# Will this change to a Trainium2 kernel pass its check?

The kernel runs 3 model parts in a row (dinov, qwen, clip) on the 8 cores of one Trainium2 chip. It is written with Tile and Bass and kept as a source tree under src/, which a build step joins into one file. The check builds it, runs it in the instruction-level simulator with the race detector on, and compares the outputs with a reference. The source before the change passes.

## The change

~~~diff
--- a/src/qwen/plan.py
+++ b/src/qwen/plan.py
@@ -23,6 +23,7 @@
     at = p.row(at, "down:passes", orecv=(960, 2), wo0=9216, wo1=9216)
     at = p.row(at, "passes:last", wd0=6912, wd1=6912, wd2=6912, wd3=6912)
     p.row(at, "second", nrm_e=1920)
+    p.row(at + 2560, "down:second", steps=2560)
     p.row(p.row(at, "chains:passes", sm=(2560, 2)), "second:passes", osend=(960, 2), h2=(960, 2))
     p.row(at, "last:tail", rows=(1024, 8))
     p.row(
--- a/src/qwen/qkv.py
+++ b/src/qwen/qkv.py
@@ -2,7 +2,7 @@
 from src.common.names import ALU, BF16, F32, P
 from src.qwen.config import CT, E, HQ, KT, PT
 WAIT_KV = 7000
-FIRST_KV = (5000, 9500)
+FIRST_KV = (8000, 9500)
 def kv_slots(k, ch):
     span = slice(ch * CT + PT, (ch + 1) * CT)
     return [k.kT[:, span], k.vT[:, span]]
--- a/src/qwen/stages.py
+++ b/src/qwen/stages.py
@@ -32,7 +32,10 @@
     if l == 0:
         yield from residual(k, ch)
     k.drv.spawn(queries(k, l, ch), rank=0 if l == ch == 0 else 1)
-    if l == 0 and ch:
+    if l == ch == 0:
+        yield Need("qT", 0, 0, 1)
+        start.masks(k)
+    elif l == 0:
         yield Need("settled")
     yield from attention(k, l, ch)
     yield from project(k, l, ch)
--- a/src/qwen/start.py
+++ b/src/qwen/start.py
@@ -80,9 +80,8 @@
     yield 200, 0
     gain_columns(k)
     yield 100, 0
-    masks(k)
 def count_up(k):
-    k.steps = k.tile("sq", [RP, 2, CORES, OT], F32, "steps")
+    k.steps = k.tile("steps", [RP, 2, CORES, OT], F32)
     k.nc.gpsimd.iota(
         k.steps[:, 0], pattern=[[0, CORES], [1, OT]], base=0, channel_multiplier=0, allow_small_or_imprecise_dtypes=True
     )
~~~

## Review

The change adds one row at offset at plus 2560 in plan.py. What does the plan place there, and which bounds and spans does each row name?

~~~text
$ cat -n src/qwen/plan.py | sed -n '1,70p'
1	from src.common.arena import Plan
2	def plan(before):
3	    p = Plan("qwen", before)
4	    at = p.row(
5	        "kept", "down:passes", mask=3200, kT=1280, vT=1280, v=1280, prm=192, gpk=32, rope=640, pos=64, prows=256
6	    )
7	    at = p.row(at, "down:tail", x0=1920, x1=1920)
8	    p.row(at, "second:passes", r0=(32, 2), inv=(160, 2))
9	    p.row("small", "second:passes", rstd=(160, 2), rcol=(32, 2), rdiag=(160, 2))
10	    p.row("early", "passes:last", wgate1=6144, wup1=6144)
11	    p.row("queue", "gates2:passes", wk=3072, wv=3072, wq=(4608, 4))
12	    p.row("wq", "down:last", _=18432, wgate0=6144, wup0=6144)
13	    at = p.row("late", "passes:last", hid=5760)
14	    at = p.row(at, "passes:tail", ysend=(2560, 2), ysum=2560)
15	    at = p.row(at, "passes:last", th=(1280, 2))
16	    at = p.row(at, "last:tail", xb=(320, 4))
17	    p.row(at, "chains:passes", pT=4800, p=(1280, 2), nrm=1920, mix=(960, 2))
18	    p.row(
19	        "dinov.y.end", "second:passes", qT=(960, 2), h1=(1920, 2), ropea3=960, ropeb3=960, ropea1=320, ropeb1=320,
20	        top=(32, 4),
21	    )
22	    at = p.row("wide", "down:last", h2all=(7680, 2))
23	    at = p.row(at, "down:passes", orecv=(960, 2), wo0=9216, wo1=9216)
24	    at = p.row(at, "passes:last", wd0=6912, wd1=6912, wd2=6912, wd3=6912)
25	    p.row(at, "second", nrm_e=1920)
26	    p.row(p.row(at, "chains:passes", sm=(2560, 2)), "second:passes", osend=(960, 2), h2=(960, 2))
27	    p.row(at, "last:tail", rows=(1024, 8))
28	    p.row(
29	        "wd0", "down:chains", xin0=3072, xin1=3072, sq=3072, cs=1024, brow=2048, tab=(960, 2), sm_e=(1280, 4),
30	        pT_e=4800, p_e=(640, 4), mix_e=960,
31	    )
32	    at = p.row("right", "passes:last", wgate2=6144, wup2=6144, wgate3=6144, wup3=6144, wgate4=2304, wup4=2304)
33	    p.row(at, "passes:tail", yrecv=7680)
34	    p.banks(0, "second:passes", s=2)
35	    p.banks(2, "second", e=(1, 3))
36	    p.banks(2, "chains:last", f=(1, 4))
37	    p.banks(6, "chains:passes", m=(1, 2))
38	    p.banks(7, "last:tail", o=1)
39	    return p
~~~

The change makes the first chunk wait for qT and then call start.masks. How does stages.py order the chunks?

~~~text
$ cat -n src/qwen/stages.py | sed -n '1,80p'
1	from src.common.driver import Need, PeDriver, after
2	from src.common.exchange import Block
3	from src.common.matmul import warm
4	from src.common.names import BF16, CORES, ENG, P
5	from src.common.rows import Handover
6	from src.common.sync import follow
7	from src.qwen import loads, start
8	from src.qwen.attention import attention, project
9	from src.qwen.config import CHUNKS, KT, LAYERS, OT, Qwen
10	from src.qwen.ffn import BESIDE, down, finals, gate_up, solo_gate_up, y_landing
11	from src.qwen.norm import ffn_input, first_norm, later_norm, residual
12	from src.qwen.qkv import keys_values, kv_slots, queries
13	H2_WAIT = 1000
14	READS = 8
15	LAST_ROWS_WAIT = 5000
16	ROWS_WAIT = 3800
17	def chain_landing(k, l, ch, pair):
18	    n = k.split[ch] = 2 if l == ch == 0 else 1
19	    k.orecv[ch] = k.tile("orecv", [P, KT, OT], BF16, f"orecv{l}_{ch}")
20	    k.h2in[ch] = k.tile("h2all", [P, n, CORES, KT // n, OT], BF16, f"h2all{l}_{ch}")
21	    outs = [*kv_slots(k, ch), k.orecv[ch][:], *(k.h2in[ch][:, i] for i in range(n))]
22	    if pair:
23	        k.exchange.release(("h1", ch))
24	        k.h1in[ch] = k.tile("h1", [P, 2, KT, OT], BF16, f"h1_{l}_{ch}")
25	        outs.append(k.h1in[ch][:, 1])
26	    return Block(outs, 2 + n + pair, reads=READS)
27	def chain(k, l, ch):
28	    yield from (later_norm if l else first_norm)(k, l, ch)
29	    if l == 0 and ch:
30	        yield Need("alone")
31	    yield from keys_values(k, l, ch)
32	    if l == 0:
33	        yield from residual(k, ch)
34	    k.drv.spawn(queries(k, l, ch), rank=0 if l == ch == 0 else 1)
35	    if l == 0 and ch:
36	        yield Need("settled")
37	    yield from attention(k, l, ch)
38	    yield from project(k, l, ch)
39	    yield from ffn_input(k, l, ch, by_table=l == 0 and ch == 0)
40	    k.drv.post("sent", l, ch)
41	    k.drv.post("h2", l, ch, wait=H2_WAIT if l == ch == 0 else 6000)
42	def main(k):
43	    drv, link = k.drv, k.exchange.open
44	    steps = [(l, ch) for l in range(LAYERS) for ch in range(CHUNKS)]
45	    for i, (l, ch) in enumerate(steps):
46	        yield Need("h2", l, ch)
47	        if i == 0:
48	            yield Need("alone")
49	            k.early = False
50	            k.nc.scalar.preload_act_table_set("exp_and_others")
51	            drv.spawn(forward(k), rank=8, wait=3000)
52	        k.exchange.settle()
53	        solo = i + 1 == len(steps)
54	        yield from (solo_gate_up if solo else gate_up)(k, l, ch)
55	        if i == 0:
56	            yield Need("sent", 0, 1)
57	            yield Need("forwarded")
58	            k.inbound.image.land()
59	            link(y_landing(k, l, ch))
60	        yield from down(k, l, ch, solo)
61	        if l + 1 < LAYERS:
62	            yield Need("h2", *steps[i + 1])
63	            link(chain_landing(k, l + 1, ch, pair=True) + y_landing(k, *steps[i + 1]))
64	            drv.spawn(after(("y", l, ch), chain(k, l + 1, ch)), rank=1)
65	        elif ch == 0:
66	            yield Need("h2", *steps[i + 1])
67	            k.outbound.open(y_landing(k, *steps[i + 1]) + k.more)
68	            k.stream.passed("last pass", None)
69	            drv.post("out link")
70	            drv.spawn(after(("first rows",), beside_last(k)), rank=1)
71	    for event in [("beside",), *(("left", CHUNKS - 1, i) for i in range(BESIDE))]:
72	        yield Need(*event)
73	def beside_last(k):
74	    yield from k.beside
75	    k.drv.post("beside")
76	def forward(k):
77	    yield Need("settled")
78	    for piece in k.inbound.image.pieces(4):
79	        piece()
80	        yield 0, 5000
~~~

The steps row begins 2560 bytes after the end of the wd0 to wd3 row, inside the span that sm=(2560, 2) takes on plan.py line 26; which phases overlap depends on the arena. How does the arena check rows?

~~~text
$ cat -n src/common/arena.py | sed -n '1,80p'
1	import math
2	from concourse import mybir
3	from src.common.names import F32, P
4	STAGES = (
5	    "ln1", "exact", "attend", "oproj", "gates", "gates2", "down",
6	    "second",
7	    "chains", "passes", "last",
8	    "tail",
9	    "start", "rest",
10	)
11	BANK_BYTES = 2048
12	SIZES = {
13	    "shared": 1600,
14	    "kept": 12544,
15	    "small": 1376,
16	    "early": 12288,
17	    "queue": 36864,
18	    "late": 38656,
19	    "wide": 72640,
20	    "right": 36864,
21	}
22	AREAS, END = {}, 0
23	for _name, _size in SIZES.items():
24	    AREAS[_name] = END
25	    END += _size
26	class Slot:
27	    def __init__(self, start, size, bufs, life):
28	        first, _, last = life.partition(":")
29	        self.start, self.size, self.bufs, self.end = start, size, bufs, start + size * bufs
30	        self.first, self.last = STAGES.index(first), STAGES.index(last or first)
31	    def meets(self, other):
32	        bytes_meet = self.start < other.end and other.start < self.end
33	        return bytes_meet and self.first <= other.last and other.first <= self.last
34	class Plan:
35	    def __init__(self, layer, before=()):
36	        self.layer, self.sbuf, self.psum = layer, {}, {}
37	        self.places = dict(AREAS)
38	        for plan in before:
39	            self.places |= {f"{plan.layer}.{name}": slot.start for name, slot in plan.sbuf.items()}
40	            self.places |= {f"{plan.layer}.{name}.end": slot.end for name, slot in plan.sbuf.items()}
41	    def row(self, at, life, **slots):
42	        return self._row(self.sbuf, self.places.get(at, at), life, slots)
43	    def banks(self, at, life, **slots):
44	        return self._row(self.psum, at, life, slots)
45	    def _row(self, space, at, life, slots):
46	        for name, size in slots.items():
47	            assert name not in space, f"{self.layer}: slot {name} is planned twice"
48	            size, bufs = size if isinstance(size, tuple) else (size, 1)
49	            slot = Slot(at, size, bufs, life)
50	            if name != "_":
51	                space[name] = slot
52	                self.places[name] = slot.start
53	            at = slot.end
54	        return at
55	def check(plans, space, end):
56	    slots = [(f"{p.layer}.{name}", s) for p in plans for name, s in getattr(p, space).items()]
57	    for i, (name, s) in enumerate(slots):
58	        assert s.end <= end, f"{space}: {name} ends at {s.end}, behind {end}"
59	        for other, o in slots[:i]:
60	            assert not s.meets(o), f"{space}: {name} ({s.start}-{s.end}) and {other} ({o.start}-{o.end}) meet"
61	class Tiles:
62	    def __init__(self, arena, plan):
63	        self.arena, self.plan = arena, plan
64	    def _tile(self, pool, space, unit, slot, shape, dtype, name):
65	        s = space[slot]
66	        size = math.prod(shape[1:]) * mybir.dt.size(dtype)
67	        assert shape[0] <= P and size <= s.size * unit, f"{self.plan.layer}.{slot}: {shape} needs {size} bytes"
68	        tag = f"{self.plan.layer}_{slot}"
69	        return pool.tile(shape, dtype, name=name or tag, tag=tag, bufs=s.bufs, offset=s.start * unit)
70	    def tile(self, slot, shape, dtype, name=None):
71	        return self._tile(self.arena.sbuf, self.plan.sbuf, 1, slot, shape, dtype, name)
72	    def bank(self, slot, shape, dtype, name=None):
73	        return self._tile(self.arena.psum, self.plan.psum, BANK_BYTES, slot, shape, dtype, name)
74	    def whole(self, slot, dtype=F32, name=None):
75	        return self.bank(slot, [P, BANK_BYTES // mybir.dt.size(dtype)], dtype, name)
76	class Arena:
77	    def __init__(self, tc, stack, plans):
78	        check(plans, "sbuf", END)
79	        check(plans, "psum", 8)
80	        self.sbuf = stack.enter_context(tc.sbuf_pool(name="sbuf", bufs=1, reuse_waits="tile"))
~~~

Plan line 26 places sm and then osend and h2 after it. What does start.py emit from tables through masks, and which shape does steps have?

~~~text
$ cat -n src/qwen/start.py | sed -n '78,125p'
78	def tables(k):
79	    rope_tables(k)
80	    yield 200, 0
81	    gain_columns(k)
82	    yield 100, 0
83	    masks(k)
84	def count_up(k):
85	    k.steps = k.tile("sq", [RP, 2, CORES, OT], F32, "steps")
86	    k.nc.gpsimd.iota(
87	        k.steps[:, 0], pattern=[[0, CORES], [1, OT]], base=0, channel_multiplier=0, allow_small_or_imprecise_dtypes=True
88	    )
89	def masks(k):
90	    nc, keys = k.nc, k.steps[:, 1]
91	    nc.vector.tensor_tensor(out=keys, in0=k.steps[:, 0], in1=spread(k.pos[:, RT:], 2, OT), op=ALU.add)
92	    for r in range(RT):
93	        write_mask(nc, k.mask[:, 1 + r, :], keys.rearrange("p b t -> p (b t)"), k.pos[:, r:r + 1], NEG)
~~~

The first chunk now waits for the qT need of part 1 before its masks. Who posts it and in which order are the queries of layer 0 run?

~~~text
$ cat -n src/qwen/qkv.py | sed -n '1,75p'
1	from src.common.matmul import copy_out, spread, sums
2	from src.common.names import ALU, BF16, F32, P
3	from src.qwen.config import CT, E, HQ, KT, PT
4	WAIT_KV = 7000
5	FIRST_KV = (5000, 9500)
6	def kv_slots(k, ch):
7	    span = slice(ch * CT + PT, (ch + 1) * CT)
8	    return [k.kT[:, span], k.vT[:, span]]
9	def kv_exchange(k, ch):
10	    own = slice(ch * CT, ch * CT + PT)
11	    slot = lambda s: slice(ch * CT + s * PT, ch * CT + (s + 1) * PT)
12	    moves = lambda rank: [(t[:, own], {rank ^ 2 * s: t[:, slot(s)]}) for s in (2, 3, 1) for t in (k.kT, k.vT)]
13	    k.exchange.post(moves, kv_slots(k, ch), kind=("kv", ch), sources=[k.kT[:, own], k.vT[:, own]])
14	def rope_into(k, out, src, tables, heads):
15	    nc = k.nc
16	    lo, hi = slice(0, E // 2), slice(E // 2, E)
17	    a, b = (k.tile(f"{n}{heads}", [P, heads, PT], F32) for n in ("ropea", "ropeb"))
18	    for to, of in ((lo, hi), (hi, lo)):
19	        nc.vector.tensor_tensor(out=b[to], in0=src[of], in1=spread(tables[of, 1], 1, heads), op=ALU.mult)
20	    nc.vector.tensor_tensor(out=a[:], in0=src, in1=spread(tables[:, 0], 1, heads), op=ALU.mult)
21	    nc.vector.tensor_tensor(out=out, in0=a[:], in1=b[:], op=ALU.add)
22	def keys_values(k, l, ch):
23	    nc, h1 = k.nc, k.h1[ch]
24	    ps = [k.room(f"ps_{what}{l}_{ch}", F32, l, ch)[:, :PT] for what in "kv"]
25	    own = slice(ch * CT, ch * CT + PT)
26	    if h1.finish:
27	        h1.finish()
28	        yield 500, 0
29	    for i, what in enumerate("kv"):
30	        w, = k.weights[what, l]
31	        sums(nc, ps[i], [(w[:, j, :], h1.at(j)) for j in range(KT)], last=False)
32	    for i, what in enumerate("kv"):
33	        sums(nc, ps[i], [h1.bias[what]], first=False)
34	    yield 1100, 0
35	    k.exchange.release(("kv", ch))
36	    rope_into(k, k.kT[:, own].unsqueeze(1), ps[0].unsqueeze(1), h1.tables, 1)
37	    if h1.rstd is None:
38	        copy_out(nc.scalar, k.vT[:, own], ps[1])
39	    else:
40	        nc.vector.tensor_tensor(out=k.vT[:, own], in0=ps[1], in1=h1.rstd, op=ALU.mult)
41	    kv_exchange(k, ch)
42	    k.drv.post("kv", l, ch, wait=WAIT_KV if l else FIRST_KV[ch])
43	def queries(k, l, ch):
44	    nc, w, h1 = k.nc, k.weights["q", l], k.h1[ch]
45	    qT = k.tile("qT", [P, HQ, PT], BF16, f"qT{l}_{ch}")
46	    k.qT[ch] = qT[:].rearrange("p h t -> p (h t)")
47	    for part in range(2):
48	        ps = k.room(f"ps_q{l}_{ch}_{part}", F32, l, ch)
49	        acc = lambda i: ps[:, i * PT:(i + 1) * PT]
50	        for half in range(2):
51	            for j in range(half * 6, half * 6 + 6):
52	                for i in range(3):
53	                    pair = (w[j // 3][:, j % 3, (3 * part + i) * E:(3 * part + i + 1) * E], h1.at(j))
54	                    mm, = sums(nc, acc(i), [pair], first=j == i == 0, last=False, skip_group_check=True)
55	                    if j % 6 == i == 0:
56	                        k.stream.passed(("q", l, ch, 2 * part + half), mm)
57	            yield 740, 0
58	        for i in range(3):
59	            sums(nc, acc(i), [h1.bias[f"q{part * 3 + i}"]], first=False, skip_group_check=True)
60	        src = ps[:, :3 * PT].rearrange("p (h t) -> p h t", t=PT)
61	        rope_into(k, qT[:, part * 3:part * 3 + 3], src, h1.tables, 3)
62	        k.drv.post("qT", l, ch, part, wait=120 + 1800)
63	        yield 120, 0
~~~

The mask is read by the scores of attention. Where does attention.py read k.mask, and does any read come before start.masks in its new place?

~~~text
$ cat -n src/qwen/attention.py | sed -n '1,80p'
1	from src.common.driver import Need
2	from src.common.matmul import copy_out, sums, turns
3	from src.common.names import ALU, BF16, F32, P
4	from src.common.softmax import ScoreTile, turned
5	from src.common.sync import apart
6	from src.qwen.config import CHUNKS, CT, E, HQ, KT, NEG, OT, PT, ROWS, RP, RT, SCALE, T
7	from src.qwen.stages import heat
8	WAIT_O = 6000
9	HEAT_TURN, HEAT_MIX = 3, 1
10	class Softmax:
11	    def __init__(self, k, l, ch):
12	        self.k, self.l, self.ch, self.n = k, l, ch, ch + 1
13	        self.keys = self.n * CT
14	        self.blocks = [(at, min(P, self.keys - at)) for at in range(0, self.keys, P)]
15	        self.full = sum(size == P for at, size in self.blocks)
16	        self.first = l == ch == 0
17	        self.pT = k.tile(k.slot("pT", l, ch), [P, T // P, ROWS], BF16, f"pT{l}_{ch}")
18	        self.made, self.max_of, self.both = {}, {}, None
19	    def bank(self, r):
20	        k, name = self.k, f"ps_s{self.l}_{self.ch}_{r}"
21	        if self.first and r >= 2:
22	            return k.room(name, F32, self.l, self.ch).rearrange("p (o t) -> p o t", o=1)
23	        if self.n > 1 or r % 2 == 0:
24	            self.both = k.bank("s", [P, CHUNKS, 512], F32, name)
25	        return self.both if self.n > 1 else self.both[:, r % 2:r % 2 + 1]
26	    def score(self, r):
27	        k, nc, l, ch, n = self.k, self.k.nc, self.l, self.ch, self.n
28	        s, shared = self.bank(r), n == 1 and r % 2 and not (self.first and r >= 2)
29	        for c in range(n):
30	            pair = (k.qT[ch][:, r * RP:(r + 1) * RP], k.kT[:, c * CT:(c + 1) * CT])
31	            mm, = sums(nc, s[:RP, c, :CT], [pair])
32	        k.stream.passed(("s", l, ch, r), mm)
33	        mask = k.mask[:, 0:r + 2:r + 1, :] if n > 1 else k.mask[:, 1 + r:2 + r, :]
34	        room = 1 if self.first else CHUNKS
35	        sm = k.tile(k.slot("sm", l, ch), [RP, room, CT], F32, f"sm{l}_{ch}_{r}")
36	        top = k.tile("top", [RP, 4], F32, f"top{l}_{ch}_{r}")
37	        p = k.tile(k.slot("p", l, ch), [RP, room * CT], BF16, f"p{l}_{ch}_{r}")
38	        self.made[r] = made = ScoreTile(nc, sm[:, :n], p[:, :self.keys], top[:])
39	        if shared:
40	            apart(k.tc, mm, self.max_of[r - 1], "the two score tiles are on banks of their own")
41	        self.max_of[r] = made.negate([(slice(None), s[:RP, :n, :CT], mask)], SCALE, -2 * NEG)
42	        made.exponentiate()
43	    def normalize(self, r):
44	        self.made[r].invert()
45	        self.made[r].normalize(self.k.nc.vector)
46	    def turn(self, r):
47	        k, nc, full = self.k, self.k.nc, self.full
48	        view = k.room(f"ps_p{self.l}_{self.ch}_{r}", BF16, self.l, self.ch)[:].rearrange("p (b r) -> p b r", r=P)
49	        turned(nc, k.ident, view, self.made[r].probs, self.blocks)
50	        rows = slice(r * RP, (r + 1) * RP)
51	        engine = nc.vector if self.first and r >= 2 else nc.scalar
52	        copy_out(engine, self.pT[:, :full, rows], view[:, :full, :RP])
53	        for b, (at, size) in enumerate(self.blocks):
54	            if size < P:
55	                copy_out(engine, self.pT[:size, b, rows], view[:size, b, :RP])
56	def turn_values(k, l, ch, sx):
57	    nc, blocks, full = k.nc, sx.blocks, sx.full
58	    first = ch * (CT // P)
59	    ps = k.room(f"ps_vT{l}_{ch}", BF16, l, ch)
60	    for b, (at, size) in enumerate(blocks[first:]):
61	        turns(nc, k.ident, [(ps[:size, b * E:(b + 1) * E], k.vT[:, at:at + size])])
62	    def copy():
63	        whole = full - first
64	        copy_out(nc.vector, k.v[:, first:full].rearrange("p b e -> p (b e)"), ps[:, :whole * E])
65	        if blocks[-1][1] < P:
66	            size = blocks[-1][1]
67	            copy_out(nc.vector, k.v[:size, full], ps[:size, whole * E:(whole + 1) * E])
68	    return copy
69	def attention(k, l, ch):
70	    nc = k.nc
71	    yield Need("kv", l, ch)
72	    yield Need("qT", l, ch, 0)
73	    sx = Softmax(k, l, ch)
74	    n, blocks = sx.n, sx.blocks
75	    sx.score(0)
76	    yield 164 * n, 0 if n == 1 else 900
77	    sx.score(1)
78	    yield 164 * n, 0
79	    if sx.first:
80	        yield Need("qT", l, ch, 1)
~~~

Needs and posts are held by the driver. How does it take Need, post with a wait, and rank, and can an unmet need block?

~~~text
$ cat -n src/common/driver.py | sed -n '1,80p'
1	class Stream:
2	    def __init__(self, gen, rank, at=0):
3	        self.gen, self.rank, self.at, self.needs = gen, rank, at, ()
4	class Driver:
5	    def __init__(self):
6	        self.now, self.streams, self.events = 0, [], {}
7	    def post(self, *event, wait=0):
8	        self.events[event] = self.now + wait
9	    def since(self, stream):
10	        if any(e not in self.events for e in stream.needs):
11	            return None
12	        return max([stream.at, *(self.events[e] for e in stream.needs)])
13	    def run(self, until=None):
14	        while self.streams and (until is None or until in self.streams):
15	            if stream := self.choose():
16	                self.advance(stream)
17	class Need:
18	    def __init__(self, *event):
19	        self.event = event
20	def after(event, gen):
21	    yield Need(*event)
22	    yield from gen
23	def pieces(steps, at_once=1):
24	    cost, held, pe = next(steps, None), 0, 0
25	    while cost is not None:
26	        step, cost = cost, next(steps, None)
27	        if isinstance(step, Need):
28	            yield step
29	            continue
30	        ops = [op if isinstance(op[0], tuple) else (op,) for op in step.ops]
31	        time = lambda on_pe: 1000 * sum(max(t for _, t in some) for some in ops if (some[0][0] == "pe") == on_pe)
32	        held, pe = held + (time(True) > 0), pe + time(True)
33	        if held == at_once or not time(True) or not isinstance(cost, type(step)):
34	            yield pe, time(False)
35	            held = pe = 0
36	class PeDriver(Driver):
37	    def __init__(self, idle):
38	        super().__init__()
39	        self.idle = idle
40	    def spawn(self, gen, rank, wait=0):
41	        self.streams.append(stream := Stream(gen, rank, self.now + wait))
42	        self.streams.sort(key=lambda s: s.rank)
43	        return stream
44	    def choose(self):
45	        times = [(self.since(s), s) for s in self.streams]
46	        ready = [s for at, s in times if at is not None and at <= self.now]
47	        if ready:
48	            return ready[0]
49	        later = [at for at, s in times if at is not None]
50	        assert later, f"every stream waits: {[s.needs for s in self.streams]}"
51	        self.idle(self.now, min(later))
52	        self.now = min(later)
53	    def advance(self, stream):
54	        stream.needs = ()
55	        try:
56	            step = next(stream.gen)
57	        except StopIteration:
58	            self.streams.remove(stream)
59	            return
60	        if isinstance(step, Need):
61	            stream.at, stream.needs = self.now, (step.event,)
62	        else:
63	            pe, wait = step
64	            self.now += pe
65	            stream.at = self.now + wait
~~~

attention.py line 71 needs kv and line 72 needs the first half of the queries; scores 0 and 1 read the mask at line 33. What comes after line 80 in attention, and which streams and engines does it feed?

~~~text
$ cat -n src/qwen/attention.py | sed -n '78,150p'
78	    yield 164 * n, 0
79	    if sx.first:
80	        yield Need("qT", l, ch, 1)
81	        sx.score(2)
82	        sx.score(3)
83	        copy = turn_values(k, l, ch, sx)
84	        for r in range(RT):
85	            sx.normalize(r)
86	        copy()
87	        yield 600, 1200
88	        for r in range(RT):
89	            sx.turn(r)
90	            yield 183, 0 if r + 1 < RT else 250
91	    else:
92	        copy = turn_values(k, l, ch, sx)
93	        sx.normalize(0)
94	        copy()
95	        yield 200, 500 + 1200 * (n - 1)
96	        yield Need("qT", l, ch, 1)
97	        for r in range(RT):
98	            sx.turn(r)
99	            if r + 2 < RT:
100	                sx.score(r + 2)
101	            if r + 1 < RT:
102	                sx.normalize(r + 1)
103	            heat(k, HEAT_TURN)
104	            yield 164 * n + 61 * len(blocks), 250 + 250 * n if r + 1 < RT else 600
105	    ps = k.room(f"ps_mix{l}_{ch}", F32, l, ch)
106	    sums(nc, ps[:, :ROWS], [(k.v[:size, b, :], sx.pT[:size, b, :]) for b, (at, size) in enumerate(blocks)])
107	    mix = k.tile(k.slot("mix", l, ch), [P, HQ, PT], BF16, f"mix{l}_{ch}")
108	    copy_out(nc.scalar, mix[:].rearrange("p h t -> p (h t)"), ps[:, :ROWS])
109	    k.mix[ch] = mix
110	    heat(k, HEAT_MIX)
111	    yield 246 * len(blocks), 700
112	def project(k, l, ch):
113	    nc, w, mix = k.nc, k.weights["o", l], k.mix[ch]
114	    send, kind = k.source("osend", [P, KT, OT], f"osend{l}_{ch}")
115	    recv = k.orecv[ch]
116	    x = k.x[ch]
117	    for i in range(2):
118	        ks = slice(i * 6, (i + 1) * 6)
119	        ps = k.room(f"ps_o{l}_{ch}_{i}", F32, l, ch)
120	        for m in range(6):
121	            sums(nc, ps[:, m * PT:(m + 1) * PT], [(w[i][:, h, m * P:(m + 1) * P], mix[:, h, :]) for h in range(HQ)])
122	        view = ps[:, :6 * PT].rearrange("p (m t) -> p m t", t=PT)
123	        copy_out(nc.scalar, send[:, ks], view[:, :, OT:])
124	        nc.vector.tensor_tensor(out=x[:, ks], in0=x[:, ks], in1=view[:, :, :OT], op=ALU.add)
125	        yield 1500, 0
126	    k.exchange.swap((recv[:], send[:]), kind=kind, sources=[send[:]])
127	    k.drv.post("swapped", l, ch)
128	    yield 0, 1500 if l == ch == 0 else WAIT_O if l else 7000
129	    nc.vector.tensor_tensor(out=x[:], in0=x[:], in1=recv[:], op=ALU.add)
~~~

The stages after line 76 post settled. Who waits for it, and what do the first streams look like, from line 76 on?

~~~text
$ cat -n src/qwen/stages.py | sed -n '76,150p'
76	def forward(k):
77	    yield Need("settled")
78	    for piece in k.inbound.image.pieces(4):
79	        piece()
80	        yield 0, 5000
81	    k.drv.post("forwarded")
82	def heat(k, n, cols=512):
83	    if k.early and k.alone and n:
84	        junk = k.whole("f", name=f"junk{k.nc.next_id()}")
85	        warm(k.nc, junk[:, :cols], k.ones[:], k.ones[:, 0:1].to_broadcast([P, cols]), n)
86	def context(*parts):
87	    k = Qwen(*parts)
88	    k.drv = PeDriver(idle=lambda now, until: heat(k, int((until - now) * 0.85 / 213), 256))
89	    k.stream.plan(loads.plan(k))
90	    return k
91	def ahead(k):
92	    start.ahead(k)
93	    first, second = (chain_landing(k, 0, ch, pair=False) for ch in range(CHUNKS))
94	    return Handover(k.exchange, [k.xin[:1], k.xin[1:]], start.token_rows(k)), first + second
95	def beside_start(k, pieces, inbound):
96	    for ours in (True, False):
97	        for pe in iter(pieces.__next__, None):
98	            yield max(pe, 0), max(-pe, 0)
99	        if ours:
100	            k.drv.spawn(last_rows(k, inbound), rank=0, wait=LAST_ROWS_WAIT)
101	    k.alone = True
102	    k.drv.post("alone")
103	    yield 0, 1500
104	    for part in range(len(inbound.image.own)):
105	        inbound.image.arrive(part)
106	    k.exchange.settle_reads(0)
107	    k.drv.post("settled")
108	def last_rows(k, inbound):
109	    inbound.hand.arrive(1)
110	    k.drv.post("rows")
111	    yield 0, 0
112	def run(k, pieces, inbound, outbound, behind, more, beside):
113	    k.inbound, k.outbound, k.more, k.beside = inbound, outbound, more, beside
114	    with k.tc.manual_schedule(engines={ENG.PE, ENG.Activation, ENG.DVE, ENG.Pool}):
115	        tables = k.nc.scalar.preload_act_table_set("natural_log_exp_and_others")
116	        follow(k.tc, tables, behind, "it would be loaded at once, and replaced by the set of dinov's SiLU")
117	        inbound.hand.arrive(0)
118	        k.drv.spawn(start.tables(k), rank=0)
119	        k.drv.spawn(chain(k, 0, 0), rank=1, wait=ROWS_WAIT)
120	        k.drv.spawn(beside_start(k, pieces, inbound), rank=2)
121	        k.drv.spawn(after(("rows",), after(("swapped", 0, 0), chain(k, 0, 1))), rank=1)
122	        k.drv.run(until=k.drv.spawn(main(k), rank=9))
~~~

The tile slots are chosen by name and the exchange sources by kind. How do slot, room, source and alone in config.py work?

~~~text
$ cat -n src/qwen/config.py | sed -n '1,80p'
1	from src.common.layer import Layer
2	from src.common.names import ALL_AXES, BF16, CORES, P
3	T, D, LAYERS = 640, 1536, 2
4	KT = D // P
5	CHUNKS = 2
6	CT = T // CHUNKS
7	OT = CT // CORES
8	PT = 2 * OT
9	HQ, E = 6, 128
10	ROWS = HQ * PT
11	RT, RP = 4, 120
12	F = 8960 // CORES
13	FT = 9
14	SCALE = 0.088388348
15	NEG = -1.0e37
16	NEXT_D = 1280
17	def rows_of(rank, ch):
18	    return [(ch * CT + rank * OT, OT)], slice(0, D)
19	def fw(m):
20	    return min(P, F - m * P)
21	class Qwen(Layer):
22	    def __init__(self, *parts):
23	        super().__init__(*parts)
24	        self.early = True
25	        self.alone = False
26	        self.turn = 0
27	        for name in ("h1", "qT", "mix", "h2", "hid", "h1in", "h2in", "orecv", "yin", "split"):
28	            setattr(self, name, {})
29	        self.turns = {}
30	        self.finals = []
31	    def source(self, slot, shape, name):
32	        turn = self.turns[slot] = 1 - self.turns.get(slot, 1)
33	        self.exchange.release((slot, turn))
34	        return self.tile(slot, shape, BF16, name), (slot, turn)
35	    def slot(self, name, l, ch):
36	        return f"{name}_e" if l == ch == 0 else name
37	    def room(self, name, dtype, l, ch):
38	        first = "f" if self.alone else "e"
39	        return self.whole(first if self.early and l == ch == 0 else "m", dtype, name)
40	def input_shard_spec():
41	    return {
42	        "w_q": (None, None, "hbm"),
43	        "w_k": (None, None, "hbm"),
44	        "w_v": (None, None, "hbm"),
45	        "b_q": (None, "hbm"),
46	        "b_k": (None, "hbm"),
47	        "b_v": (None, "hbm"),
48	        "w_o": (None, "hbm", None),
49	        "w_gate": (None, None, ALL_AXES),
50	        "w_up": (None, None, ALL_AXES),
51	        "w_down": (None, ALL_AXES, None),
52	    }
~~~

The arena's meets rule compares the declared stages and bytes of each pair, so steps in down:second is clear of sm in chains:passes, of osend and h2 behind it, and of nrm_e (1920 bytes from the start of the row). Which dinov rows of the wide area reach bytes 2560 to 5120 past the end of wd3, and until which stage?

~~~text
$ cat -n src/dinov/plan.py | sed -n '1,50p'
1	from src.common.arena import Plan
2	def plan(before):
3	    p = Plan("dinov", before)
4	    at = p.row("kept", "ln1:gates2", x2=6912, gotA=2304, gotB=2304)
5	    p.row(at, "ln1:attend", zeros=1024)
6	    at = p.row(
7	        "small", "ln1:attend", bias_qkv=32, ga=64, ba=32, head_rows=32, safe=32, scale=32, top=32, judge_tmp=128,
8	        any_unsafe=32, vec_rows=256, ffn_rows=256,
9	    )
10	    p.row(at, "ln1:second", vec=384, bo_ls=64)
11	    p.row("early", "ln1", raw_q=4608, raw_k=4608, _=3072, raw_v=4608)
12	    p.row("early", "attend:gates", w0=(2048, 24))
13	    p.row("early", "gates2:second", down_early=(6144, 2))
14	    p.row("right", "ln1:oproj", woA=(3072, 8), woB=(6144, 2))
15	    p.row("right", "gates:second", down=(6144, 6))
16	    at = p.row(
17	        "late", "ln1:attend", h=27648, w_qkv=13824, q01=2304, k01=2304, qk2=2304, kq2=2304, v=3584, mix=3456,
18	        mixA=2304, mixB=2304, inv=96, own_x=6144, ls_row=3072, mix_exact=3456,
19	    )
20	    p.row(
21	        at, "ln1", xt0=3072, xt1=3072, xt2=3072, xt3=3072, xt4=3072, ln1_row=6144, bias_row=1152,
22	        sq_q01=2304, sq_k01=2304, sq_qk2=2304, stats=(96, 2), mv=(32, 2), rstd=(32, 2), xn=(3072, 2),
23	    )
24	    at = p.row(at, "attend", exp0=2048, exp1=2048, exp2=2048, exp3=2048, exp4=2048, exp5=2048)
25	    p.row(at, "attend:gates2", w1_ahead=(2048, 11))
26	    p.row(
27	        at, "exact", x_q=6912, x_k=6912, x_joined=3072, x_top=32, x_shift=32, x_prob=2304, x_total=32,
28	        x_probT=2304, x_inv=32, x_unsafe=32,
29	    )
30	    p.row(
31	        "late", "oproj:second", hid=(2304, 4), hid_got=(2304, 4), x2h=6912, rows0=(512, 2), rows1=(512, 2), rows2=(256, 2), rows3=(256, 2),
32	        y=(288, 3),
33	    )
34	    p.row(
35	        "wide", "oproj:gates2", h2all=6912, w1=(2048, 13), xb=1728, c=3456, rstd2=288, act=(1152, 3)
36	    )
37	    p.banks(0, "ln1", turn0=1, turn1=1, pq01=(1, 2), pk01=(1, 2), pqk2=(1, 2))
38	    p.banks(0, "exact:attend", score0=2, score1=2, acc=3, side=1)
39	    p.banks(0, "oproj:gates2", b0=1, b1=1, b2=1, b3=1, b4=1, b5=1, b6=1, b7=1)
40	    p.banks(0, "down", down0s=(1, 3), turned0=(1, 2))
41	    p.banks(5, "second", turned1=1)
42	    p.banks(6, "down:second", down1s=(1, 2))
43	    return p
~~~

dinov gives turned1 bank 5 and down1s banks 6 and 7 in second. The later attention may now fall after alone, when heat takes f banks. Does ffn_input hold an e or f bank over a yield?

~~~text
$ cat -n src/qwen/norm.py | sed -n '74,135p'
74	def later_norm(k, l, ch):
75	    h1 = k.h1in[ch]
76	    xg = with_gain(k, k.x[ch], k.vec.col("g_a", l * KT, KT))
77	    r = yield from rstd_of(k, k.x[ch], f"n1_{l}_{ch}", by_table=False)
78	    times(k.nc, h1[:, 0], xg[:], row=r)
79	    k.exchange.swap((h1[:, 1], h1[:, 0]), kind=("h1", ch), sources=[h1[:, 0]])
80	    yield 0, WAIT_H1
81	    whole = lambda name, i: (k.vec.rows[:], spread(k.ident[:, k.vec.where[name][0] + i], 1, PT))
82	    bias = {f"q{h}": whole("b_q", l * HQ + h) for h in range(HQ)} | {"k": whole("b_k", l), "v": whole("b_v", l)}
83	    k.h1[ch] = SimpleNamespace(at=lambda j: h1[:, :, j, :], rstd=None, finish=None, tables=k.rope[:, ch], bias=bias)
84	def ffn_input(k, l, ch, by_table=False):
85	    xg = with_gain(k, k.x[ch], k.vec.col("g_m", l * KT, KT), k.slot("nrm", l, ch))
86	    r = yield from rstd_of(k, k.x[ch], f"n2_{l}_{ch}", by_table)
87	    n = k.split[ch]
88	    h2, kind = k.source("h2", [P, n, KT // n, OT], f"h2_{l}_{ch}")
89	    every = k.h2in[ch]
90	    for i in range(n):
91	        times(k.nc, h2[:, i], xg[:, i * KT // n : (i + 1) * KT // n], row=r)
92	        k.exchange.broadcast(every[:, i], h2[:, i], later=True, kind=kind, repeat="R p k t -> S p R k t")
93	    k.h2[ch] = lambda j: every[:, j * n // KT, :, j % (KT // n), :]
~~~

The listing shows that ffn_input calls rstd_of, but not the body of rstd_of, so its bank use stays open here. The waits of reused bytes are likely rather than read. The remaining hazards come out in favour of the change. Does the check on the changed kernel agree with this weighing?

## Verdict

1. The change gives steps a slot of its own, moves masks from tables to chain (0, 0) behind Need qT 0 0 1, and raises FIRST_KV[0] from 5000 to 8000.
2. Bytes: steps takes 2560 to 5120 past the end of wd3, for down:second. sm there is chains:passes, osend begins at 5120 with h2 behind it, and nrm_e ends at 1920. dinov's w1_ahead covers the place but ends in gates2. By arena.py lines 31-33 none of these meets it. The shape is 2 x 8 x 40 x 4 = 2560 bytes, so it fits.
3. Masks: before, tables wrote them at rank 0. Now the chain emits them before attention, whose line 33 reads k.mask. Chunk 1 starts after swapped 0 0, so its reads also follow.
4. Needs: queries is spawned before the new Need and posts part 1 at qkv.py line 62 without needing masks, so no stream waits for ever. Chunk 1 still needs settled.
5. Banks: attention may now fall after alone, when heat takes f banks. In chunk (0, 0) attention and project use each room bank before they yield, so the move from e to f strands none there; the bank inside rstd_of, called by ffn_input, was not read.
6. Open: the readers of w1_ahead, and Tile's own waits for reused bytes, were not read. The iota on Pool likely waits for them. This weighs most, and likely holds.

Forecast: passes.

## The check

~~~text
tile_stack_dinov_qwen_clip.py: 49 modules, 3673 lines
Relative error of output 0 in the simulator: 2.994e-03
Relative error of output 1 in the simulator: 5.941e-03
Relative error of output 2 in the simulator: 6.088e-03
1 passed
~~~

## What the pass rests on

With steps in sq the build ended in a deadlock: the sq tile of norm.py line 29 waits for the slot that steps holds. The other thing the change rests on is masks before attention. What does the check report when masks comes after it?

The call of masks before attention in chain (0, 0) is what puts the writes of k.mask rows 1 to 4 ahead of the scores that read them at attention.py line 33. With the call after attention nothing makes the four scores wait for a mask, and DVE runs them first. Only row 0 of the tile has been filled by zero_fills there, and the rows behind it lie where dinov's x2 or its neighbours were. The scores should read bytes last written through another tensor.

~~~diff
--- a/src/qwen/stages.py
+++ b/src/qwen/stages.py
@@ -34,10 +34,11 @@
     k.drv.spawn(queries(k, l, ch), rank=0 if l == ch == 0 else 1)
     if l == ch == 0:
         yield Need("qT", 0, 0, 1)
-        start.masks(k)
     elif l == 0:
         yield Need("settled")
     yield from attention(k, l, ch)
+    if l == ch == 0:
+        start.masks(k)
     yield from project(k, l, ch)
     yield from ffn_input(k, l, ch, by_table=l == 0 and ch == 0)
     k.drv.post("sent", l, ch)
~~~

A bad read is likely: the simulator should stop at the score reduction of softmax.py line 28 in chunk 0, whose mask operand is uninitialized or holds bytes last written through a dinov tile.

~~~text
tile_stack_dinov_qwen_clip.py: 49 modules, 3674 lines
E   concourse.bass_interp.WorkerFailure: Worker process crashed during simulation: 3 (exit code 1), 7 (exit code 1)
E   Worker 3 raised RuntimeError: Attempt to read data for sbuf tensor qwen_mask_6678 (id: 221) accessed memory that's potentially conflicting with
E     - dinov_x2_106 (debug: Some(OpDebugInfo(OpDebugInfoData { op_name: None, tensorizer_id: None, filename: Some("tile_stack_dinov_qwen_clip.py"), lineno: Some(238), bass_funcname: Some("common_arena__Tiles._tile"), kernel_name: Some("test_tile_stack_dinov_qwen_clip:timed_kernel"), 
E    [len(self.mem_ids) = 866]
E   caused by RuntimeError: in instruction I-13122: OpDebugInfo(OpDebugInfoData { op_name: None, tensorizer_id: None, filename: Some("tile_stack_dinov_qwen_clip.py"), lineno: Some(1232), bass_funcname: Some("common_softmax__ScoreTile.negate"), kernel_name: Some("test_tile_stack_dinov_qwen_clip:timed_kernel"), 
E   (The other workers' errors are in this exception's `raised`, and on stderr.)
1 failed
~~~

## Why

In the changed kernel, chain (0, 0) in src/qwen/stages.py calls start.masks behind Need qT 0 0 1 and before attention, so k.mask rows 1 to 4 are written ahead of the scores that read them at attention.py line 33; the check passed. The last run moved only that call behind attention, and worker 3 failed in ScoreTile.negate on qwen_mask bytes potentially conflicting with dinov_x2. That bears out the order of masks and scores. For the separate steps slot there is only the reported deadlock, whose output is not printed. No run isolates FIRST_KV or the offset of steps.

To carry away: in the source before the change and in the changed version masks came before the scores and both passed, while masks after attention gave a bad read.

Read before the verdict: src/qwen/plan.py:1-70, src/qwen/stages.py:1-80, src/common/arena.py:1-80, src/qwen/start.py:78-125, src/qwen/qkv.py:1-75, src/qwen/attention.py:1-80, src/common/driver.py:1-80, src/qwen/attention.py:78-150, src/qwen/stages.py:76-150, src/qwen/config.py:1-80, src/dinov/plan.py:1-50, src/qwen/norm.py:74-135.
